# Will this change to a Trainium2 kernel pass its check?

The kernel runs 3 model parts in a row (lintf, moonenc, read2) on the 8 cores of one Trainium2 chip. It is written with Tile and Bass and kept as a source tree under src/, which a build step joins into one file. The check builds it, runs it in the instruction-level simulator with the race detector on, and compares the outputs with a reference. The source before the change passes.

## The change

~~~diff
--- a/src/lintf/layer.py
+++ b/src/lintf/layer.py
@@ -41,7 +41,7 @@
     with exchange.open_(k, 2, t.part[1]) as cc:
         send_tiles(k, cc, t.part[1], t.yq)
 def total(k, t):
-    return other.Total(k, t)
+    other.total(k, t)
 def keep_rows(k, t):
     rows = k.nc.dram_tensor("y0_mine", [96, 1024], BF)
     for y0, cols in zip(t.y0, (slice(0, FIRST), slice(FIRST, WIDTH))):
--- a/src/lintf/plan.py
+++ b/src/lintf/plan.py
@@ -22,7 +22,7 @@
         ("w_dn", "moon", 54912, (128, 4, 1024), BF),
         *((f"h2A{c}", "flip", 32768 + 3072 * c, (128, 8, 2, 96), BF) for c in range(4)),
         ("hidT", "table", 0, (128, 4, 6, 128), BF),
-        ("part0", "flip", 0, (96, 8, 416), BF), ("part1", "flip", 6656, (96, 8, 608), BF),
+        ("part0", "flip", 0, (96, 8, 416), BF), ("part1", "moon", 0, (96, 8, 608), BF),
         ("sT", "live", 0, (128, 6, 2, 256), BF),
         ("qkT", "live", 6144, (128, 3, 768), BF),
         *((f"yp{i}", "live", 2048 * i, (128, 416), BF) for i in range(6)),
@@ -34,7 +34,7 @@
         ("res", "live", 13856, (96, 1024), F32),
         *((f"h2T{c}", "mail", 384 * c, (128, 2, 96), BF) for c in range(4)),
         ("h2", "live", 19616, (96, 1024), BF),
-        ("y0_0", "flip", 16384, (96, 416), BF), ("y0_1", "flip", 17216, (96, 608), BF),
+        ("y0_0", "mail", 0, (96, 416), BF), ("y0_1", "moon", 9984, (96, 608), BF),
     ])
     t.x = [getattr(t, f"x{i}") for i in range(6)]
     t.w = [t.w_q, t.w_k, t.w_v]
--- a/src/lintf/rest.py
+++ b/src/lintf/rest.py
@@ -1,5 +1,5 @@
 from src.common.arena import PSUM
-from src.common.core import counts
+from src.common.core import counts, touch, whole
 from src.common.products import product
 from src.lintf import finish
 from src.lintf.config import FIRST, HALF, TILES
@@ -27,18 +27,15 @@
         done[(k.e3, self.count)] = [t.hidT, t.w_dn, *(t.yq[i] for i in sorted(tiles)), *(k.banks[b] for b in BANKS)]
         if self.x is not None:
             done[(k.e1, 1)] = [self.x, t.y0[0]]
-class Total:
-    def __init__(self, k, t):
-        self.k, self.t = k, t
-    def fill(self):
+def total(k, t):
+    done = {}
+    with k.tc.tile_critical(name="lintf_rest", done=done):
+        touch(k.nc.vector, t.y0[1])
         for h in range(2):
-            finish.total(self.k, self.t, 1, h, BANKS[h]).then_inc(self.k.e2, 1)
-    def after(self):
-        for h in range(2):
-            self.k.nc.vector.wait_ge(self.k.e2, h + 1)
-            finish.add(self.k, self.t, 1, h, BANKS[h]).then_inc(self.k.e3, 1)
-    def end(self, done):
-        k, t = self.k, self.t
-        counts(done, (k.e2, 2))
-        done[(k.e3, 2)] = [t.y0[1], t.part[1], t.res, k.const.ones, k.const.b_mdown, k.const.ident, *(k.banks[b] for b in BANKS)]
+            finish.total(k, t, 1, h, BANKS[h]).then_inc(k.mm, 1)
+            k.nc.vector.wait_ge(k.mm, h + 1)
+            finish.add(k, t, 1, h, BANKS[h]).then_inc(k.mm_d, 1)
+        counts(done, (k.mm, 2))
+        done[(k.mm_d, 2)] = [t.y0[1], t.part[1], t.res, k.const.ones, k.const.b_mdown, k.const.ident, *(k.banks[b] for b in BANKS)]
+        whole(done)
 
--- a/src/moonenc/norm.py
+++ b/src/moonenc/norm.py
@@ -25,8 +25,6 @@
         put.then_inc((k.flip_a, k.flip_d)[g], 1)
     if beside:
         beside.after()
-    else:
-        warm.inline(k, PSUM["idle"], 2)
 def ready(k, left_a, left_d):
     k.nc.tensor.wait_ge(k.flip_a, left_a + 1)
     k.nc.tensor.wait_ge(k.flip_d, left_d + 1)
--- a/src/read2/gate.py
+++ b/src/read2/gate.py
@@ -1,18 +1,22 @@
 from src.common.arena import PSUM
-from src.common import constants, flips
+from src.common import constants, flips, warm
 from src.common.core import Act, Alu, counts, touch, whole
 from src.common.products import product
 from src.read2 import roots
 from src.read2.config import HID, KT, rows_of
-def fold(k, t):
-    done, gain = {}, constants.column(k, "read2_g_m")
-    with k.tc.tile_critical(name="read_fold", done=done):
+class Fold:
+    def __init__(self, k, t):
+        self.k, self.t = k, t
+    def fill(self):
+        warm.inline(self.k, PSUM["idle"], 13)
+    def after(self):
+        k, t, gain = self.k, self.t, constants.column(self.k, "read2_g_m")
         for kk in range(KT):
             n, w = rows_of(kk), t.w_gu[:, kk].rearrange("p j n -> p (j n)")
-            put = k.nc.gpsimd.tensor_scalar(w[:n], w[:n], gain[:n, kk:kk + 1], None, op0=Alu.mult)
-        k.nc.gpsimd.memset(t.hf[:, KT - 1:, :], 0.0).then_inc(k.e0, 1)
-        done[(k.e0, 1)] = [t.w_gu, t.hf, k.const.cols]
-        whole(done)
+            put = k.nc.vector.tensor_scalar(w[:n], w[:n], gain[:n, kk:kk + 1], None, op0=Alu.mult)
+        put.then_inc(k.e3, 1)
+    def end(self, done):
+        done[(self.k.e3, 1)] = [self.t.w_gu, self.k.const.cols]
 def hidden(k, t):
     nc, ps = k.nc, k.banks[PSUM["read.gate"]]
     roots.squares(k, t, t.xA[:])
--- a/src/read2/layer.py
+++ b/src/read2/layer.py
@@ -2,7 +2,7 @@
 from src.common.core import BF
 from src.read2 import enter, gate, gather, merge, readout
 def fold(k, t):
-    gate.fold(k, t)
+    return gate.Fold(k, t)
 def clear(k, t):
     merge.clear(k, t)
 def enter_and_share(k, t, x):
--- a/src/read2/merge.py
+++ b/src/read2/merge.py
@@ -1,15 +1,16 @@
 from src.common.arena import PSUM
 from src.common import flips, softmax, warm
 from src.common.core import Alu, AX, counts, touch, whole
-from src.read2.config import WIDTH
+from src.read2.config import KT, WIDTH
 BANKS = PSUM["read.merge"]
 def clear(k, t):
     done = {}
     with k.tc.tile_critical(name="read_clear", done=done):
         for one in t.oA:
             k.nc.gpsimd.memset(one[:], 0.0)
+        k.nc.gpsimd.memset(t.hf[:, KT - 1:, :], 0.0)
         k.nc.gpsimd.memset(t.stA[:], 1.0).then_inc(k.e0, 1)
-        done[(k.e0, 1)] = [*t.oA, t.stA]
+        done[(k.e0, 1)] = [*t.oA, t.stA, t.hf]
         whole(done)
 def weights(k, t):
     nc = k.nc
--- a/src/schedule.py
+++ b/src/schedule.py
@@ -42,17 +42,17 @@
     moonenc.attend_and_share(k, mt, 0, 4)
     table.run(k, rt, 4)
     moonenc.finish(k, mt, 0, 0, lintf.rest(k, lt, 6))
-    lintf.share_rest(k, lt)
-    n = weights.run("load_table5", n, moonenc_plan.qkvo_loads(mt, ins, 1) + dn1 + tables[:2] + tables[5:], pace=4)
-    moonenc.enter_and_share(k, mt, 1, mt.x, lintf.total(k, lt))
-    y0 = lintf.keep_rows(k, lt)
+    n = weights.run("load_table5", n, moonenc_plan.qkvo_loads(mt, ins, 1) + dn1 + tables[:2], pace=4)
+    moonenc.enter_and_share(k, mt, 1, mt.x)
     table.run(k, rt, 0)
     moonenc.attend_and_share(k, mt, 1, 4)
     table.run(k, rt, 1)
-    moonenc.finish(k, mt, 1, 0)
-    n = weights.run("load_read", n, read2_plan.mlp_loads(rt, ins), pace=5)
-    read2.fold(k, rt)
+    n = weights.run("load_read", n, read2_plan.mlp_loads(rt, ins) + tables[5:], pace=5)
+    moonenc.finish(k, mt, 1, 0, read2.fold(k, rt))
+    lintf.share_rest(k, lt)
     read2.enter_and_share(k, rt, mt.x)
+    lintf.total(k, lt)
+    y0 = lintf.keep_rows(k, lt)
     read2.clear(k, rt)
     moonenc.round_rows(k, mt)
     read2.gate_and_share(k, rt)
~~~

## Review

The diff moves lintf.share_rest and lintf.total in src/schedule.py behind moonenc.finish of layer 1, and gives part1, y0_0 and y0_1 new arenas in src/lintf/plan.py. Which tiles, arenas and offsets does the whole of src/lintf/plan.py declare, and what stands around the two changed hunks?

~~~text
$ cat -n src/lintf/plan.py | sed -n '1,70p'
1	from src.common.core import BF, F32
2	def place(k):
3	    t = k.arena.place_all("lintf", [
4	        *((f"x{i}", "table", 2048 * i, (128, 1024), BF) for i in range(6)),
5	        ("xT", "table", 12288, (128, 8, 768), BF),
6	        *((f"w_{n}", "table", 24576 + 2048 * j, (128, 8, 128), BF) for j, n in enumerate("qkv")),
7	        ("high", "table", 30720, (6, 384), BF),
8	        ("pairs", "table", 31488, (6, 384), BF),
9	        ("rows", "table", 32256, (6, 6, 128), BF),
10	        ("six", "table", 33792, (128, 6, 6), BF),
11	        ("b6", "table", 33888, (128, 8, 6), BF),
12	        ("sel", "table", 34016, (128, 12), BF), ("low", "table", 34048, (6, 1), F32), ("one", "table", 34080, (128, 1), F32),
13	        ("e", "table", 39936, (128, 3, 256), F32),
14	        ("w_g", "table", 43008, (128, 8, 3, 128), BF),
15	        ("qk", "table", 33792 + 320, (128, 3, 384), BF),
16	        ("g_row", "table", 36864, (1, 1024), BF), ("b_row", "table", 50688, (1, 1024), BF), ("b_qkv", "table", 52736, (1, 384), BF),
17	        ("state", "table", 53504, (128, 2, 65), BF),
18	        ("g_cols", "const", 1440, (128, 8), F32),
19	        ("w_o", "flip", 0, (128, 8, 1024), BF),
20	        ("w_up", "flip", 16384, (128, 8, 512), BF),
21	        ("b_up", "flip", 54272, (128, 4), F32),
22	        ("w_dn", "moon", 54912, (128, 4, 1024), BF),
23	        *((f"h2A{c}", "flip", 32768 + 3072 * c, (128, 8, 2, 96), BF) for c in range(4)),
24	        ("hidT", "table", 0, (128, 4, 6, 128), BF),
25	        ("part0", "flip", 0, (96, 8, 416), BF), ("part1", "flip", 6656, (96, 8, 608), BF),
26	        ("sT", "live", 0, (128, 6, 2, 256), BF),
27	        ("qkT", "live", 6144, (128, 3, 768), BF),
28	        *((f"yp{i}", "live", 2048 * i, (128, 416), BF) for i in range(6)),
29	        *((f"yq{i}", "table", 46080 + 1216 * i, (128, 608), BF) for i in range(6)),
30	        ("va", "flip", 51200, (128, 6, 2, 65), BF),
31	        ("mix", "live", 13856, (128, 6, 128), BF),
32	        ("mixT", "mail", 0, (128, 8, 6, 16), BF),
33	        ("mixA", "mail", 1856, (128, 8, 96), BF),
34	        ("res", "live", 13856, (96, 1024), F32),
35	        *((f"h2T{c}", "mail", 384 * c, (128, 2, 96), BF) for c in range(4)),
36	        ("h2", "live", 19616, (96, 1024), BF),
37	        ("y0_0", "flip", 16384, (96, 416), BF), ("y0_1", "flip", 17216, (96, 608), BF),
38	    ])
39	    t.x = [getattr(t, f"x{i}") for i in range(6)]
40	    t.w = [t.w_q, t.w_k, t.w_v]
41	    t.y0 = [t.y0_0, t.y0_1]
42	    t.h2A, t.h2T = [t.h2A0, t.h2A1, t.h2A2, t.h2A3], [t.h2T0, t.h2T1, t.h2T2, t.h2T3]
43	    t.yp, t.yq = ([getattr(t, f"{name}{i}") for i in range(6)] for name in ("yp", "yq"))
44	    t.part = [t.part0, t.part1]
45	    return t
46	def first_loads(t, ins):
47	    rows = [(t.g_row, t.g_row[:], ins["lintf_g_a"].rearrange("(o n) -> o n", o=1)), (t.b_row, t.b_row[:], ins["lintf_b_a"].rearrange("(o n) -> o n", o=1))]
48	    x = [(t.x[i], t.x[i][:], ins["lintf_x"][128 * i:128 * i + 128, :]) for i in range(6)]
49	    w = [(t.w[j], t.w[j][:], ins["lintf_w_" + n].rearrange("(p k) n -> p k n", p=128)) for j, n in enumerate("qkv")]
50	    own = [(t.b_qkv, t.b_qkv[:, 128 * j:128 * j + 128], ins["lintf_b_" + n].rearrange("(o n) -> o n", o=1)) for j, n in enumerate("qkv")]
51	    return [*rows, w[0], w[1], w[2], x[1], x[0], *own, *x[2:]]
52	FIRST_QUEUES = (0, 1, 0, 1, 0, 1) + 8 * (0,)
53	def later_loads(t, ins):
54	    loads = []
55	    for w, n, order, parts in ((t.w_o, "w_o", "(k p)", 4), (t.w_up, "w_mup", "(p k)", 2), (t.w_dn, "w_mdown", "(k p)", 2)):
56	        src = ins["lintf_" + n].rearrange(f"{order} n -> p k n", p=128)
57	        step = src.shape[1] // parts
58	        loads += [(w, w[:, c * step:(c + 1) * step, :], src[:, c * step:(c + 1) * step, :]) for c in range(parts)]
59	    return loads
~~~

The diff reorders calls in src/schedule.py, so the order of every layer and weight load around the hunk decides how long each tile lives. What does src/schedule.py call before and after lintf.share_rest, lintf.total and lintf.keep_rows, and which loads are split into the tables slices?

~~~text
$ cat -n src/schedule.py | sed -n '1,75p'
1	from src.common import constants, core, norms, own, stream
2	from src.lintf import fold
3	from src.lintf import layer as lintf
4	from src.lintf import plan as lintf_plan
5	from src.moonenc import layer as moonenc
6	from src.moonenc import plan as moonenc_plan
7	from src.read2 import layer as read2
8	from src.read2 import plan as read2_plan
9	from src.read2 import table
10	def run(tc, ins, outs):
11	    k = core.Core(tc)
12	    k.const, k.norm, k.own = constants.place(k), norms.place(k), own.place(k)
13	    lt, mt, rt = lintf_plan.place(k), moonenc_plan.place(k), read2_plan.place(k)
14	    with tc.manual_schedule():
15	        program(k, lt, mt, rt, ins, outs)
16	    k.close()
17	def program(k, lt, mt, rt, ins, outs):
18	    weights = stream.Stream(k)
19	    tables = read2_plan.table_loads(rt, ins)
20	    n = weights.run("load_first", 0, lintf_plan.first_loads(lt, ins), queues=lintf_plan.FIRST_QUEUES)
21	    norms.prepare(k)
22	    constants.prepare(k)
23	    fold.selectors(k, lt)
24	    own.prepare(k)
25	    small = constants.late_loads(k.const, ins) + moonenc_plan.angle_loads(mt, ins)
26	    n = weights.run("load_lintf", n, lintf_plan.later_loads(lt, ins) + moonenc_plan.qkvo_loads(mt, ins, 0) + small)
27	    lintf.attend_and_share(k, lt)
28	    constants.turn_late(k)
29	    lintf.fold_up(k, lt, 5)
30	    lintf.project_and_share(k, lt)
31	    moonenc.heads(k, mt)
32	    moonenc.tables(k, mt)
33	    (up0, dn0), (up1, dn1) = (moonenc_plan.mlp_loads(mt, ins, l) for l in range(2))
34	    n = weights.run("load_moon0", n, up0 + dn0 + tables[2:3], pace=1)
35	    lintf.expand_and_share(k, lt, 10)
36	    table.run(k, rt, 2)
37	    lintf.finish(k, lt)
38	    n = weights.run("load_table3", n, tables[3:5], pace=2)
39	    moonenc.enter_and_share(k, mt, 0, lt.y0[0], lintf.rest(k, lt, 0, mt.x))
40	    table.run(k, rt, 3)
41	    n = weights.run("load_moon1", n, up1, pace=3)
42	    moonenc.attend_and_share(k, mt, 0, 4)
43	    table.run(k, rt, 4)
44	    moonenc.finish(k, mt, 0, 0, lintf.rest(k, lt, 6))
45	    lintf.share_rest(k, lt)
46	    n = weights.run("load_table5", n, moonenc_plan.qkvo_loads(mt, ins, 1) + dn1 + tables[:2] + tables[5:], pace=4)
47	    moonenc.enter_and_share(k, mt, 1, mt.x, lintf.total(k, lt))
48	    y0 = lintf.keep_rows(k, lt)
49	    table.run(k, rt, 0)
50	    moonenc.attend_and_share(k, mt, 1, 4)
51	    table.run(k, rt, 1)
52	    moonenc.finish(k, mt, 1, 0)
53	    n = weights.run("load_read", n, read2_plan.mlp_loads(rt, ins), pace=5)
54	    read2.fold(k, rt)
55	    read2.enter_and_share(k, rt, mt.x)
56	    read2.clear(k, rt)
57	    moonenc.round_rows(k, mt)
58	    read2.gate_and_share(k, rt)
59	    table.run(k, rt, 5)
60	    read2.sum_and_share(k, rt)
61	    halves = [(y0[:, 512 * c:512 * c + 512], outs[0][:, 512 * c:512 * c + 512]) for c in range(2)]
62	    read2.read_and_share(k, rt, halves, (mt.y1[:], outs[1]), 7)
63	    read2.finish(k, rt, outs[2], 30)
~~~

src/lintf/plan.py line 29 places yq at table 46080 + 1216*i, and part1, y0_0, y0_1 leave flip for moon 0, mail 0, moon 9984; src/schedule.py now uses yq after the layer 1 loads and table.run 0 and 1. Which tiles of src/read2/plan.py lie in table, moon and mail, and which loads are tables[:2], tables[5:] and mlp_loads?

~~~text
$ cat -n src/read2/plan.py | sed -n '1,75p'
1	from src.common.core import BF, F32
2	from src.read2.config import GROUP, GROUPS, PAIRS
3	def place(k):
4	    t = k.arena.place_all("read", [
5	        *((f"tab{q}", "table", 9216 * q, (128, 8, 576), BF) for q in range(PAIRS)),
6	        *((f"wide{q}", "flip", 9216 * q, (128, 4, 1024), BF) for q in range(PAIRS)),
7	        *((f"last{q}", "flip", 9216 * q + 8192, (128, 512), BF) for q in range(PAIRS)),
8	        ("P", "moon", 0, (128, 3, 512), BF),
9	        ("PT", "moon", 3072, (128, 3, 4, 128), BF),
10	        ("acc", "moon", 6144, (128, 576), F32),
11	        ("o", "mail", 0, (128, 576), BF),
12	        ("st", "mail", 1152, (128, 2), F32),
13	        ("diag", "moon", 9600, (128, 8, 128), BF),
14	        ("w_gu", "moon", 16640, (128, 5, 2, 192), BF),
15	        ("w_dn", "moon", 20480, (96, 2, 640), BF),
16	        ("x2", "moon", 23040, (16, 640), BF),
17	        ("sg", "moon", 24320, (128, 192), F32),
18	        ("hid", "moon", 25088, (128, 192), BF),
19	        ("hidT", "moon", 25472, (96, 2, 128), BF),
20	        ("xT", "mail", 1664, (128, 5, 16), BF),
21	        ("xA", "mail", 1856, (128, 8, 5, 16), BF),
22	        ("xK", "moon", 27424, (128, 5, 128), BF),
23	        ("sq", "moon", 28704, (128, 5, 128), BF),
24	        ("yT", "mail", 0, (128, 8, 5, 16), BF),
25	        ("yA", "moon", 31264, (128, 8, 5, 16), BF),
26	        ("z", "moon", 32544, (128, 5, 16), F32),
27	        ("zT", "mail", 1664, (128, 5, 16), BF),
28	        ("hA", "mail", 1856, (128, 8, 5, 16), BF),
29	        ("hf", "moon", 34304, (128, 6, 128), BF),
30	        ("mx", "moon", 35840, (128, GROUPS), F32),
31	        ("sums", "moon", 35904, (128, GROUPS), F32),
32	        ("neg", "moon", 35968, (128, 4), F32),
33	        ("alpha", "moon", 36000, (128, 4), F32),
34	        ("wt", "moon", 36128, (128, 8), F32),
35	        ("all", "moon", 36160, (128, 8), F32),
36	        ("tiny", "moon", 36192, (128, 4), F32),
37	        ("ms", "moon", 36224, (128, 1), F32),
38	        ("rstd", "moon", 36256, (128, 1), F32),
39	        *((f"oA{g}", "moon", 41600 + 2304 * g, (128, 2, 576), BF) for g in range(4)),
40	        ("stA", "moon", 50816, (128, 8, 2), F32),
41	        ("res", "mail", 0, (128, 576), BF),
42	    ])
43	    t.oA = [getattr(t, f"oA{g}") for g in range(4)]
44	    for name in ("tab", "wide", "last"):
45	        setattr(t, name, [getattr(t, f"{name}{q}") for q in range(PAIRS)])
46	    return t
47	def mlp_loads(t, ins):
48	    out = []
49	    for j, n in enumerate(("w_gate", "w_up")):
50	        src = ins["read2_" + n]
51	        out.append((t.w_gu, t.w_gu[:, :4, j, :], src[:512].rearrange("(k p) n -> p k n", p=128)))
52	        out.append((t.w_gu, t.w_gu[:64, 4, j, :], src[512:]))
53	    src = ins["read2_w_down"].rearrange("(k p) n -> p k n", p=96)
54	    return out + [(t.w_dn, t.w_dn[:, :, :576], src), (t.w_dn, t.w_dn[:, :, 576:], src[:, :, 512:])]
55	def table_loads(t, ins):
56	    rows = 2 * GROUP
57	    return [(t.tab[q], t.tab[q][:], ins["read2_table"][rows * q:rows * q + rows].rearrange("(p b) n -> p b n", p=128)) for q in range(PAIRS)]
~~~

src/read2/plan.py places tab{q} at table 9216*q, so tab5 begins at 46080, the same byte as yq0 of src/lintf/plan.py line 29, and src/schedule.py now loads tables[5:] in load_read ahead of lintf.share_rest. The module src.common.stream issues these loads. How does Stream.run issue a load, on which queue, and what does it wait for?

~~~text
$ cat -n src/common/stream.py | sed -n '1,60p'
1	from src.common.core import whole
2	RING = 16
3	class Stream:
4	    def __init__(self, k):
5	        self.k = k
6	        self.ring = [k.tc.alloc_semaphore(f"load{r}") for r in range(RING)]
7	    def run(self, name, first, loads, pace=0, queues=(0,)):
8	        k, done = self.k, {}
9	        with k.tc.tile_critical(name=name, done=done):
10	            if pace:
11	                k.nc.sync.wait_ge(k.pace, pace)
12	            for n, (tensor, dst, src) in enumerate(loads):
13	                slot, turn = (first + n) % RING, n // RING
14	                queue = (k.nc.sync, k.nc.scalar)[queues[n % len(queues)]]
15	                if turn:
16	                    queue.wait_ge(self.ring[slot], 16 * turn)
17	                queue.dma_start(out=dst, in_=src).then_inc(self.ring[slot], 16)
18	                done[(self.ring[slot], 16 * turn + 16)] = [tensor]
19	            whole(done)
20	        return first + len(loads)
~~~

src/common/stream.py lines 9-18 show a load inside a tile_critical, waiting for k.pace and a ring slot and naming its tensor in done; those lines show no wait for yq. Both plans place their tiles through place_all. Does the arena that src.common.arena, imported in the diff, defines make the tile framework order two tiles at the same bytes, and how is an overwritten tile told apart?

~~~text
$ cat -n src/common/arena.py | sed -n '1,80p'
1	from concourse import mybir
2	BF, F32 = mybir.dt.bfloat16, mybir.dt.float32
3	SIZE = {BF: 2, F32: 4}
4	REGIONS = {
5	    "const": (0, 6400),
6	    "mail": (6400, 3392),
7	    "moon": (9792, 66560),
8	    "table": (76352, 55296),
9	    "flip": (131648, 55296),
10	    "live": (186944, 25888),
11	}
12	TOTAL = 212832
13	BANKS, PAIRED = 8, 4
14	PSUM = {
15	    "lintf.flip": (0, 1),
16	    "lintf.sums": (5, 6, 7, 5),
17	    "lintf.qkv": (2, 3), "lintf.heads": 5,
18	    "lintf.rows": 4,
19	    "lintf.scores": 6, "lintf.state": 7,
20	    "lintf.mix": (0, 1, 0),
21	    "lintf.project": (0, 1), "lintf.norm2": (2, 3),
22	    "lintf.up": (0, 1, 2, 3, 4, 5, 6, 7), "lintf.down": (0, 1, 2, 3),
23	    "lintf.finish": 0, "lintf.rest": (1, 6),
24	    "moon.angles": 5, "moon.norm": (7, 5), "moon.k_q": (0, 2), "moon.v": (4, 5), "moon.heads": (3, 6),
25	    "moon.scores": (0, 1),
26	    "moon.rows": 4, "moon.by_token": 7, "moon.weights": (5, 6),
27	    "moon.mix": (7, 0, 2),
28	    "moon.project": 0, "moon.up": (1, 2, 3), "moon.down": 4,
29	    "read.enter": 0, "read.gate": 0, "read.roots": (1, 5), "read.hid": 2, "read.down": (3, 4),
30	    "read.logits": (0, 1, 2, 3), "read.flip": (4, 5), "read.out": (6, 7), "read.merge": (0, 4),
31	    "table": (0, 1, 2, 3),
32	    "idle": 6,
33	}
34	class Arena:
35	    def __init__(self, nc):
36	        self.nc, self.base, self.placed = nc, -(-nc.sbuf_base // 32) * 32, {}
37	        self.slab = nc.sbuf_tensor("slab", [128, TOTAL // 4], F32)
38	        self.slab.__enter__()
39	    def close(self):
40	        self.slab.__exit__(None, None, None)
41	    def place(self, name, region, at, shape, dtype):
42	        first, size = REGIONS[region]
43	        need = SIZE[dtype]
44	        for n in shape[1:]:
45	            need *= n
46	        assert at % 32 == 0 and at + need <= size, f"{name}: {at} + {need} bytes in {region} ({size})"
47	        assert name not in self.placed, name
48	        self.placed[name] = self.nc.alloc_sbuf_tensor_at(name, list(shape), dtype, offset=self.base + first + at)
49	        return self.placed[name]
50	    def place_all(self, prefix, rows):
51	        out = type(prefix, (), {})()
52	        for name, region, at, shape, dtype in rows:
53	            setattr(out, name, self.place(f"{prefix}_{name}", region, at, shape, dtype))
54	        return out
~~~

src/common/arena.py lines 41-49 check bounds and names and place each tensor at a fixed slab address; those lines show no ordering of overlaps. yq0 and tab5 then share bytes from table 46080. The diff uses whole, touch and counts from src.common.core, and src/common/stream.py uses whole; both fill a dict named done. What do these helpers order, and is k.pace set up there?

~~~text
$ cat -n src/common/core.py | sed -n '1,80p'
1	from concourse import mybir
2	from src.common import arena
3	BF, F32 = mybir.dt.bfloat16, mybir.dt.float32
4	Act, Alu, AX = mybir.ActivationFunctionType, mybir.AluOpType, mybir.AxisListType
5	EVENTS = (
6	    "stat", "rsq", "shift", "scaled",
7	    "flip", "flip_a", "flip_d",
8	    "mm", "mm_a", "mm_d",
9	    "low", "exp", "top",
10	    "val", "val_a",
11	    "score", "score_a", "score_d",
12	    "pv", "pv_d", "pv_a",
13	    "e0", "e1", "e2", "e3",
14	)
15	class Core:
16	    def __init__(self, tc):
17	        self.tc, self.nc = tc, tc.nc
18	        nc = self.nc
19	        self.arena = arena.Arena(nc)
20	        self.pairs = [nc.alloc_psum_tensor(f"pair{b}", [128, 1024], F32) for b in range(arena.PAIRED // 2)]
21	        single = [nc.alloc_psum_tensor(f"bank{b}", [128, 512], F32) for b in range(arena.PAIRED, arena.BANKS)]
22	        self.banks = [pair[:, 512 * h:512 * h + 512] for pair in self.pairs for h in range(2)] + [one[:] for one in single]
23	        for name in EVENTS:
24	            setattr(self, name, tc.alloc_semaphore(name))
25	        self.pace = tc.alloc_semaphore("pace")
26	    def half(self, b):
27	        return self.banks[b].bitcast(BF)
28	    def close(self):
29	        self.arena.close()
30	def counts(done, *pairs):
31	    for event, count in pairs:
32	        done.setdefault((event, count), [])
33	def whole(done):
34	    for event, tensors in done.items():
35	        handles = {str(one.name): one for one in (getattr(t, "tensor", t) for t in tensors)}
36	        done[event] = [one[:] for one in handles.values()]
37	def touch(engine, *tensors):
38	    engine.clobber_nop([engine.lower_ap(getattr(t, "tensor", t)[:]) for t in tensors])
~~~

src/common/core.py lines 30-38 show that counts and whole name semaphore counts and whole tensors in done and that touch records an engine write; line 25 allocates k.pace, not its increments. This look follows yq, part1, y0 and pace from the diff. Which lines in src/ read or write yq, y0 and part, and which increment k.pace?

~~~text
$ grep -rnE '\.yq|\.y0\b|\.part\b|pace\b.*inc|k\.pace|self\.pace|inc.*pace' src
src/schedule.py:39:    moonenc.enter_and_share(k, mt, 0, lt.y0[0], lintf.rest(k, lt, 0, mt.x))
src/common/core.py:25:        self.pace = tc.alloc_semaphore("pace")
src/common/stream.py:11:                k.nc.sync.wait_ge(k.pace, pace)
src/moonenc/outproj.py:9:    nc.tensor.nop().then_inc(k.pace, 1)
src/moonenc/attend.py:27:                k.nc.tensor.nop().then_inc(k.pace, 1)
src/lintf/layer.py:27:    with exchange.open_(k, 2, t.part[0]) as cc:
src/lintf/layer.py:29:        send_tiles(k, cc, t.part[0], t.yp)
src/lintf/layer.py:41:    with exchange.open_(k, 2, t.part[1]) as cc:
src/lintf/layer.py:42:        send_tiles(k, cc, t.part[1], t.yq)
src/lintf/layer.py:47:    for y0, cols in zip(t.y0, (slice(0, FIRST), slice(FIRST, WIDTH))):
src/lintf/mlp.py:46:                k.nc.tensor.nop().then_inc(k.pace, 1)
src/lintf/plan.py:41:    t.y0 = [t.y0_0, t.y0_1]
src/lintf/plan.py:43:    t.yp, t.yq = ([getattr(t, f"{name}{i}") for i in range(6)] for name in ("yp", "yq"))
src/lintf/plan.py:44:    t.part = [t.part0, t.part1]
src/lintf/rest.py:19:            k.nc.scalar.copy(t.yq[i][:, HALF * h:HALF * h + HALF], bank).then_inc(k.e3, 1)
src/lintf/rest.py:22:            self.k.nc.scalar.copy(self.x[:], self.t.y0[0][:]).then_inc(self.k.e1, 1)
src/lintf/rest.py:27:        done[(k.e3, self.count)] = [t.hidT, t.w_dn, *(t.yq[i] for i in sorted(tiles)), *(k.banks[b] for b in BANKS)]
src/lintf/rest.py:29:            done[(k.e1, 1)] = [self.x, t.y0[0]]
src/lintf/rest.py:43:        done[(k.e3, 2)] = [t.y0[1], t.part[1], t.res, k.const.ones, k.const.b_mdown, k.const.ident, *(k.banks[b] for b in BANKS)]
src/lintf/finish.py:12:    parts = [(k.const.ident[:OWN, :OWN], t.part[c][:, r, mine]) for r in range(8)]
src/lintf/finish.py:16:    return k.nc.vector.tensor_tensor(t.y0[c][:, mine], k.banks[bank][:OWN, :mine.stop - mine.start], t.res[:, cols], op=Alu.add)
src/lintf/finish.py:20:        touch(k.nc.vector, t.y0[0])
src/lintf/finish.py:22:        k.nc.tensor.nop().then_inc(k.pace, 1)
src/lintf/finish.py:26:        done[(k.mm_d, 1)] = [t.y0[0], t.part[0], t.res, k.const.ones, k.const.b_mdown, k.const.ident, k.banks[BANK]]
~~~

That list shows yq read in src/lintf/layer.py line 42 and written in rest.py line 19, y0_0 in use from finish.py line 20 to keep_rows, and k.pace incremented in mlp.py 46, finish.py 22, attend.py 27 and outproj.py 9. src/schedule.py imports src/moonenc/plan.py. Which moonenc tiles lie at mail 0 to 832, moon 0 to 11200, or in w_gu's moon 16640 to 20480?

~~~text
$ cat -n src/moonenc/plan.py | sed -n '1,75p'
1	from src.common.core import BF, F32
2	from src.moonenc.config import KP
3	def place(k):
4	    rows = [(f"w_{n}{l}", "moon", 3328 * j, (KP, 4, 416), BF) for j, n in enumerate("qkv") for l in range(2)]
5	    rows += [(f"w_o{l}", "moon", 9984, (52, 8, 416), BF) for l in range(2)]
6	    for l in range(2):
7	        at = 16640 + 24960 * l
8	        rows += [
9	            (f"w_up{l}", "moon", at, (KP + 1, 4, 1664), BF),
10	            (f"w_dn{l}", "moon", at + 13312, (128, 13, 416), BF),
11	            (f"b_dn{l}", "moon", at + 24128, (1, 416), BF),
12	        ]
13	    return k.arena.place_all("moon", rows + [
14	        ("pT", "live", 0, (128, 4608), BF),
15	        ("turn", "live", 0, (96, 4, 8, 16, 2), F32),
16	        ("out", "live", 4096, (52, 8, 3, 96), BF),
17	        ("vB", "live", 4608, (52, 768), BF),
18	        ("gT", "live", 0, (128, 13, 96), BF),
19	        ("got", "live", 17952, (128, 8, 3, 96), BF),
20	        ("kB", "flip", 51200, (128, 768), BF),
21	        ("qB", "flip", 52736, (128, 768), BF),
22	        ("V", "flip", 54304, (128, 6, 53), BF),
23	        ("mix", "live", 9216, (128, 6, 52), BF),
24	        ("mixT", "live", 9856, (52, 8, 96), BF),
25	        ("hd_k", "live", 9216, (96, 8, 52), BF),
26	        ("hd_q", "live", 10048, (96, 8, 52), BF),
27	        ("mixA", "live", 11392, (52, 8, 96), BF),
28	        ("h", "live", 12928, (96, 416), BF),
29	        ("hT", "live", 24896, (128, 4, 96), BF),
30	        ("x", "live", 22848, (96, 416), F32),
31	        ("nm", "live", 24512, (128, 6), BF),
32	        ("inv", "live", 24544, (128, 6), F32),
33	        ("tab", "live", 24576, (96, 2, 16, 2), F32),
34	        ("raw", "live", 22848, (128, 6, 2, 16), BF),
35	        ("y1", "live", 12928, (96, 416), BF),
36	    ])
37	def weight(t, name, l):
38	    return getattr(t, f"{name}{l}")
39	def qkvo_loads(t, ins, l):
40	    out = []
41	    for n in "kqv":
42	        w = weight(t, f"w_{n}", l)
43	        out.append((w, w[:], ins[f"moonenc_w_{n}"][l].rearrange("(p k) n -> p k n", p=KP)))
44	    w = weight(t, "w_o", l)
45	    return out + [(w, w[:], ins["moonenc_w_o"][l].rearrange("(h e) n -> e h n", h=8))]
46	def mlp_loads(t, ins, l):
47	    up, dn, bd = (weight(t, n, l) for n in ("w_up", "w_dn", "b_dn"))
48	    return [
49	        (up, up[:KP], ins["moonenc_w_up"][l].rearrange("(p k) n -> p k n", p=KP)),
50	        (up, up[KP:, 3, :], ins["moonenc_b_up"][l].rearrange("(o n) -> o n", o=1)),
51	    ], [
52	        (dn, dn[:], ins["moonenc_w_down"][l].rearrange("(k p) n -> p k n", p=128)),
53	        (bd, bd[:], ins["moonenc_b_down"][l].rearrange("(o n) -> o n", o=1)),
54	    ]
55	def angle_loads(t, ins):
56	    return [(t.raw, t.raw[:, :, j, :], ins[n].rearrange("(i p) n -> p i n", p=128)) for j, n in enumerate(("moonenc_cos", "moonenc_sin"))]
~~~

src/moonenc/plan.py shows no mail tile, w_q1, w_k1, w_v1 at moon 0, 3328, 6656, w_o1 at 9984 and w_up0 at 16640, so part1, y0_1 and w_gu overlap those. Open hazards are those overlaps, pace 5, e3 and tab5 over yq. Which lines of lib/concourse order tile_critical by overlapping bytes, and which report a stale tensor?

~~~text
$ grep -rnE 'def tile_critical|overlap|[Ss]tale|another tensor|uninit|def clobber_nop|RaceDetect|race_detect.*(def|class)' lib/concourse
(library or docs, not printed)
~~~

The grep named lib/concourse/tile_rust.pyi line 849 for tile_critical and line 941 for overlaps; it did not show which bytes are compared. The tab5 load and the yq read in src/lintf/layer.py line 42 hang on that. Does the stub say how a tile_critical orders a block against earlier accesses to overlapping memory and against its done entries?

~~~text
$ cat -n lib/concourse/tile_rust.pyi | sed -n '845,924p'
(library or docs, not printed)
~~~

The tile_rust.pyi stub gives tile_critical's signature with done but does not say how overlapping bytes are ordered, so that question stays open. The yq read is in src/lintf/layer.py lines 41-42, after load_read in the new src/schedule.py. Does send_tiles really copy out of yq, on which engine's queue, and how does it let part1 be filled?

~~~text
$ cat -n src/lintf/layer.py | sed -n '1,56p'
1	from src.common import exchange, warm
2	from src.common.core import BF, whole
3	from src.lintf import attend, fold, mlp, outproj
4	from src.lintf import finish as last
5	from src.lintf import rest as other
6	from src.lintf.config import FIRST, WIDTH
7	def attend_and_share(k, t):
8	    attend.run(k, t)
9	    with exchange.open_(k, 1, t.mixA) as cc:
10	        gain = exchange.scatter(cc, 0, t.mixA[:], t.mixT[:].rearrange("p s i a -> p s (i a)"), "R p S t -> S p R t")
11	        exchange.arrived(cc, 0, gain, t.mixA)
12	def fold_up(k, t, idle):
13	    done = {}
14	    with k.tc.tile_critical(name="lintf_fold", done=done):
15	        warm.inline(k, 3, idle)
16	        fold.up(k, t)
17	        fold.up_uses(k, t, done)
18	        whole(done)
19	def project_and_share(k, t):
20	    with exchange.open_(k, 5, *t.h2A) as cc:
21	        outproj.run(k, t)
22	        gains = {c: exchange.gather(cc, c, t.h2A[c][:], t.h2T[c][:], "R p k t -> S p R k t", sent=4) for c in mlp.ORDER}
23	        for c in mlp.ORDER:
24	            exchange.arrived(cc, c, gains[c], t.h2A[c])
25	        exchange.left(k, cc, 4, 4, *t.h2T)
26	def expand_and_share(k, t, idle):
27	    with exchange.open_(k, 2, t.part[0]) as cc:
28	        mlp.run(k, t, idle)
29	        send_tiles(k, cc, t.part[0], t.yp)
30	def send_tiles(k, cc, part, tiles):
31	    gain = 0
32	    for i, rows in enumerate(tiles):
33	        gain += exchange.scatter(cc, 0, part[16 * i:16 * i + 16], rows[:], "R (S a) n -> S a R n", sent=1)
34	    exchange.arrived(cc, 0, gain, part)
35	    exchange.left(k, cc, 1, len(tiles), *tiles)
36	def finish(k, t):
37	    last.first(k, t)
38	def rest(k, t, first, x=None):
39	    return other.Groups(k, t, first, x)
40	def share_rest(k, t):
41	    with exchange.open_(k, 2, t.part[1]) as cc:
42	        send_tiles(k, cc, t.part[1], t.yq)
43	def total(k, t):
44	    return other.Total(k, t)
45	def keep_rows(k, t):
46	    rows = k.nc.dram_tensor("y0_mine", [96, 1024], BF)
47	    for y0, cols in zip(t.y0, (slice(0, FIRST), slice(FIRST, WIDTH))):
48	        k.nc.sync.dma_start(out=rows[:, cols], in_=y0[:])
49	    return rows
~~~

src/lintf/layer.py lines 33 and 42 show send_tiles scattering each yq row tile through exchange.scatter, so yq is really read after load_read in program order; the queue was not shown there. Does the collective opened by src/common/exchange.py order that scatter with the tab5 load, and on which engine does it issue? Pace 5 and e3 were not yet worked through.

~~~text
$ cat -n src/common/exchange.py | sed -n '1,70p'
1	from concourse import mybir
2	from concourse.replica_groups import get_cc_xor_peer_info
3	CORES = [list(range(8))]
4	BITS = mybir.dt.uint16
5	def open_(k, sems, *buffers):
6	    return k.tc.collective(replica_groups=CORES, shared_outs=[b[:] for b in buffers], sems=sems)
7	def gather(cc, n, into, source, pattern, sent=None):
8	    return cc.remote_dma_broadcast_einops(into, source, remote_sem=cc.sems[n], repeat=pattern, local_sem=cc.sems[sent] if sent else None)
9	def scatter(cc, n, into, source, pattern, sent=None):
10	    return cc.remote_dma_broadcast_einops(into, source, remote_sem=cc.sems[n], rearrange=pattern, local_sem=cc.sems[sent] if sent else None)
11	def to_first(k, cc, *sends):
12	    peers = {}
13	    for arm in k.tc.SwitchCoreId([mybir.EngineType.Pool]):
14	        rank = arm.logical % 8
15	        for r in range(8):
16	            peers[r] = get_cc_xor_peer_info(arm.logical - rank + r, r, node_id_4=arm.node_id_4)
17	        mine = peers[rank]
18	        for sems, buffers, source in sends:
19	            group = 8 // len(buffers)
20	            cc.remote_dma(buffers[rank // group][:, rank % group].bitcast(BITS), source[:].bitcast(BITS), remote_sem=cc.sems[sems[rank // group]],
21	                          pid=mine.peer_pid, routing_id=mine.peer_routing_id, dma_engine_mask=mine.peer_dma_mask)
22	        if rank == 0:
23	            for sems, buffers, _ in sends:
24	                group = 8 // len(buffers)
25	                for g, (n, buffer) in enumerate(zip(sems, buffers)):
26	                    gain = sum(peers[r].peer_dma_mask.bit_count() for r in range(group * g, group * g + group))
27	                    cc.wait_inc(cc.sems[n], gain, acquire=[buffer[:]])
28	def arrived(cc, n, gain, *buffers):
29	    cc.wait_inc(cc.sems[n], gain, acquire=[b[:] for b in buffers])
30	def left(k, cc, n, sends, *sources):
31	    cc.wait_inc(cc.sems[n], sends * k.nc.gpsimd.remote_dma_broadcast_local_sem_inc, acquire_for_writing=[s[:] for s in sources],
32	                block_collective=True)
33	def release(cc, n, *buffers):
34	    return cc.remote_sem_update_broadcast(cc.sems[n], release=[b[:] for b in buffers]).ins.remote_sem_inc()
35	def credited(cc, n, gain):
36	    cc.wait_inc(cc.sems[n], gain, block_collective=True)
37	def rows_in_pieces(k, cc, first, slot, pieces, other, room):
38	    views = [view(slot, source) for source, _ in pieces]
39	    arrived(cc, first, gather(cc, first, views[0], pieces[0][0], "R p n -> S R p n"), slot)
40	    beside = view(room, other[0])
41	    arrived(cc, first + 1, gather(cc, first + 1, beside, other[0], "R p n -> S R p n"), room)
42	    store_rows(k, views[0], pieces[0][1])
43	    credit = release(cc, first + 2, slot)
44	    store_rows(k, beside, other[1])
45	    credited(cc, first + 2, credit)
46	    arrived(cc, first + 3, gather(cc, first + 3, views[1], pieces[1][0], "R p n -> S R p n"), slot)
47	    store_rows(k, views[1], pieces[1][1])
48	def view(slot, source):
49	    rows, width = source.shape
50	    return slot.rearrange("r n -> (r n)")[:8 * rows * width].rearrange("(r p n) -> r p n", r=8, p=rows)
51	def store_rows(k, every, out):
52	    rows = out.rearrange("(i r a) n -> i r a n", i=6, r=8)
53	    for i in range(6):
54	        k.nc.sync.dma_start(out=rows[i], in_=every[:, 16 * i:16 * i + 16, :])
~~~

src/common/exchange.py lines 9-10 and 28-32 show the yq scatter as a remote DMA in a collective, with wait_inc calls for arrival and send counts; these lines show no wait that puts it ahead of tab5; its engine and the framework's overlap rule were not shown. Pace 5 and e3 stay open. Does the check read yq after tab5 has taken its bytes?

## Verdict

1. The change moves lintf.share_rest from ahead of load_table5 to behind load_read, and tables[5:] into load_read.
2. src/lintf/plan.py line 29 puts yq0 to yq5 at table 46080 + 1216*i, src/read2/plan.py line 5 puts tab5 at 9216*5 = 46080, and tab5 takes 8*576*2 = 9216 bytes, so it covers each yq.
3. Before, share_rest sent yq (src/lintf/layer.py 41-42) ahead of the tab5 load in program order. Now src/common/stream.py lines 10-17 wait for pace and ring counts, not for the send, and the load stands first. The scatter then sends table bytes as yq. If nothing ordered load and send it would be a data race; likely the framework orders overlapping bytes in program order, which gives a stale read.
4. part1 at moon 0 to 9728 lies on w_q1, w_k1, w_v1, and y0_1 at moon 9984 on w_o1 (src/moonenc/plan.py 4-5), likely used up by moonenc.finish 1. y0_0 at mail 0 meets no moonenc tile; read2's o and yT there are likely later.
5. w_gu at moon 16640 lies on w_up0, likely finished with.
6. Open: pace 5 (src/moonenc/attend.py 27 and outproj.py 9 increment it) and e3 in the beside critical were not worked through; deadlock weighs less.
7. The heaviest risk is step 3, which comes out as a read of bytes now owned by tab5.

Forecast: bad read.

## The check

~~~text
tile_stack_lintf_moonenc_read2.py: 48 modules, 2018 lines
E   concourse.bass_interp.WorkerFailure: Worker process crashed during simulation: 2 (exit code 1)
E   Worker 2 raised RuntimeError: Attempt to read data for sbuf tensor timed_kernel/lintf_yq0_154 (id: 67) accessed memory that's potentially conflicting with
E     - timed_kernel/read_tab5_213 (debug: Some(OpDebugInfo(OpDebugInfoData { op_name: None, tensorizer_id: None, filename: Some("tile_stack_lintf_moonenc_read2.py"), lineno: Some(51), bass_funcname: Some("common_arena__Arena.place"), kernel_name: Some("test_tile_stack_lintf_moonenc_read2:timed_kernel"), 
E    [len(self.mem_ids) = 175]
E   caused by RuntimeError: in instruction I-2929: OpDebugInfo(OpDebugInfoData { op_name: None, tensorizer_id: None, filename: Some("tile_stack_lintf_moonenc_read2.py"), lineno: Some(384), bass_funcname: Some("common_exchange__scatter"), kernel_name: Some("test_tile_stack_lintf_moonenc_read2:timed_kernel"), 
1 failed
~~~

## Finding the cause

The output names lintf_yq0 as the tensor read in common_exchange__scatter at instruction I-2929 and read_tab5 as the tensor that holds the bytes, which answers that the read of yq came after tab5. Which other workers, tensors or instructions does check.log report, and does it name a second conflict?

~~~text
$ grep -rnE 'Worker [0-9]+ raised|conflicting|timed_kernel/|caused by|Race|deadlock|WorkerFailure' check.log
33:RuntimeError: Attempt to read data for sbuf tensor timed_kernel/lintf_yq0_154 (id: 67) accessed memory that's potentially conflicting with
49:E   concourse.bass_interp.WorkerFailure: Worker process crashed during simulation: 2 (exit code 1)
50:E   Worker 2 raised RuntimeError: Attempt to read data for sbuf tensor timed_kernel/lintf_yq0_154 (id: 67) accessed memory that's potentially conflicting with
51:E     - timed_kernel/read_tab5_213 (debug: Some(OpDebugInfo(OpDebugInfoData { op_name: None, tensorizer_id: None, filename: Some("tile_stack_lintf_moonenc_read2.py"), lineno: Some(51), bass_funcname: Some("common_arena__Arena.place"), kernel_name: Some("test_tile_stack_lintf_moonen
53:E   caused by RuntimeError: in instruction I-2929: OpDebugInfo(OpDebugInfoData { op_name: None, tensorizer_id: None, filename: Some("tile_stack_lintf_moonenc_read2.py"), lineno: Some(384), bass_funcname: Some("common_exchange__scatter"), kernel_name: Some("test_tile_stack_lintf_moo
~~~

check.log lines 33-53 name worker 2 and the single pair yq0 and tab5, no second conflict. One possible cure is to load tab5 after lintf.share_rest and leave the other loads and the order of calls as they are. Which calls of the changed src/schedule.py stand between load_read and table.run(k, rt, 5)?

~~~text
$ cat -n src/schedule.py | sed -n '36,64p'
36	    table.run(k, rt, 2)
37	    lintf.finish(k, lt)
38	    n = weights.run("load_table3", n, tables[3:5], pace=2)
39	    moonenc.enter_and_share(k, mt, 0, lt.y0[0], lintf.rest(k, lt, 0, mt.x))
40	    table.run(k, rt, 3)
41	    n = weights.run("load_moon1", n, up1, pace=3)
42	    moonenc.attend_and_share(k, mt, 0, 4)
43	    table.run(k, rt, 4)
44	    moonenc.finish(k, mt, 0, 0, lintf.rest(k, lt, 6))
45	    n = weights.run("load_table5", n, moonenc_plan.qkvo_loads(mt, ins, 1) + dn1 + tables[:2], pace=4)
46	    moonenc.enter_and_share(k, mt, 1, mt.x)
47	    table.run(k, rt, 0)
48	    moonenc.attend_and_share(k, mt, 1, 4)
49	    table.run(k, rt, 1)
50	    n = weights.run("load_read", n, read2_plan.mlp_loads(rt, ins) + tables[5:], pace=5)
51	    moonenc.finish(k, mt, 1, 0, read2.fold(k, rt))
52	    lintf.share_rest(k, lt)
53	    read2.enter_and_share(k, rt, mt.x)
54	    lintf.total(k, lt)
55	    y0 = lintf.keep_rows(k, lt)
56	    read2.clear(k, rt)
57	    moonenc.round_rows(k, mt)
58	    read2.gate_and_share(k, rt)
59	    table.run(k, rt, 5)
60	    read2.sum_and_share(k, rt)
61	    halves = [(y0[:, 512 * c:512 * c + 512], outs[0][:, 512 * c:512 * c + 512]) for c in range(2)]
62	    read2.read_and_share(k, rt, halves, (mt.y1[:], outs[1]), 7)
63	    read2.finish(k, rt, outs[2], 30)
~~~

The place for a later tab5 load depends on who else uses the sync queue and which pace counts remain. Which lines of src/ wait or issue on nc.sync, and where do the k.pace increments and the beside calls of moonenc stand?

~~~text
$ grep -rnE 'nc\.sync|k\.pace|beside|else k\.nc|tensor_tab|\.tab\[|RING' src
src/common/stream.py:2:RING = 16
src/common/stream.py:6:        self.ring = [k.tc.alloc_semaphore(f"load{r}") for r in range(RING)]
src/common/stream.py:11:                k.nc.sync.wait_ge(k.pace, pace)
src/common/stream.py:13:                slot, turn = (first + n) % RING, n // RING
src/common/stream.py:14:                queue = (k.nc.sync, k.nc.scalar)[queues[n % len(queues)]]
src/common/exchange.py:40:    beside = view(room, other[0])
src/common/exchange.py:41:    arrived(cc, first + 1, gather(cc, first + 1, beside, other[0], "R p n -> S R p n"), room)
src/common/exchange.py:44:    store_rows(k, beside, other[1])
src/common/exchange.py:54:        k.nc.sync.dma_start(out=rows[i], in_=every[:, 16 * i:16 * i + 16, :])
src/moonenc/norm.py:5:def run(k, t, x, gain, l, flipped, left_a, left_d, idle, beside=None):
src/moonenc/norm.py:11:    if beside:
src/moonenc/norm.py:12:        beside.fill()
src/moonenc/norm.py:26:    if beside:
src/moonenc/norm.py:27:        beside.after()
src/moonenc/tail.py:5:def run(k, t, l, idle, beside=None):
src/moonenc/tail.py:13:        mlp.run(k, t, l, beside)
src/moonenc/tail.py:20:        if beside:
src/moonenc/tail.py:21:            beside.end(done)
src/moonenc/layer.py:8:def enter_and_share(k, t, l, rows, beside=None):
src/moonenc/layer.py:10:        enter.run(k, t, l, rows, beside)
src/moonenc/layer.py:18:def finish(k, t, l, idle, beside=None):
src/moonenc/layer.py:19:    tail.run(k, t, l, idle, beside)
src/moonenc/mlp.py:19:def run(k, t, l, beside):
src/moonenc/mlp.py:21:    norm.run(k, t, t.x[:], "moonenc_g_m", l, 0, 0, 0, 13, beside)
src/moonenc/enter.py:30:        table = t.tab[:, j:j + 1].rearrange("p o d e -> p o (d e)").to_broadcast(shape)
src/moonenc/enter.py:52:def run(k, t, l, rows, beside=None):
src/moonenc/enter.py:58:        norm.run(k, t, rows[:, :WIDTH], "moonenc_g_a", l, 0, 0, 0, 12, beside)
src/moonenc/enter.py:80:        if beside:
src/moonenc/enter.py:81:            beside.end(done)
src/moonenc/outproj.py:9:    nc.tensor.nop().then_inc(k.pace, 1)
src/moonenc/prepare.py:12:        nc.scalar.copy(t.tab[:], src).then_inc(k.mm_a, 1)
src/moonenc/attend.py:27:                k.nc.tensor.nop().then_inc(k.pace, 1)
src/read2/readout.py:71:            put = k.nc.tensor.matmul(k.banks[bank][:, :cols.stop - cols.start], t.PT[:, n % 3, v, :], t.tab[q][:, 4 * g + v, cols],
src/read2/plan.py:57:    return [(t.tab[q], t.tab[q][:], ins["read2_table"][rows * q:rows * q + rows].rearrange("(p b) n -> p b n", p=128)) for q in range(PAIRS)]
src/read2/table.py:8:        put = k.nc.tensor.transpose(bank[:, 128 * kk:128 * kk + 128], t.tab[q][:, b, 128 * kk:128 * kk + 128], k.const.ident[:])
src/read2/table.py:20:            put = nc.tensor.transpose(bank[64 * g:64 * g + 64, 128 * b:128 * b + 128], t.tab[q][:, 4 * g + b, 512:], k.const.ident[:])
src/read2/table.py:32:        done[(k.flip_a, 5)] = [t.tab[q], k.const.ident, t.wide[q], t.last[q], *b[base:base + 4]]
src/lintf/layer.py:48:        k.nc.sync.dma_start(out=rows[:, cols], in_=y0[:])
src/lintf/mlp.py:46:                k.nc.tensor.nop().then_inc(k.pace, 1)
src/lintf/finish.py:22:        k.nc.tensor.nop().then_inc(k.pace, 1)
~~~

The grep shows moonenc tail.py line 13 passing beside to mlp.run and line 21 calling beside.end, and outproj.py line 9 incrementing k.pace; schedule lines 50-52 stand load_read ahead of share_rest. Before a patch, does the tail critical of layer 1 name the idle bank and the e3 count, so that read2.fold's work there is covered?

~~~text
$ cat -n src/moonenc/tail.py | sed -n '1,30p'
1	from src.common import norms, warm
2	from src.common.core import counts, touch, whole
3	from src.moonenc import mlp, outproj
4	from src.moonenc.plan import weight
5	def run(k, t, l, idle, beside=None):
6	    done, c, b = {}, k.const, k.banks
7	    with k.tc.tile_critical(name=f"moon_tail{l}", done=done):
8	        touch(k.nc.vector, t.x, t.h, t.hT)
9	        touch(k.nc.scalar, t.hT, t.gT)
10	        touch(k.nc.gpsimd, k.norm.root)
11	        warm.inline(k, 4, idle)
12	        outproj.run(k, t, l)
13	        mlp.run(k, t, l, beside)
14	        more = norms.finish(k, done, 1)
15	        counts(done, (k.flip, 2), (k.flip_a, 1), (k.flip_d, 1), (k.mm, 5), (k.mm_a, 3))
16	        done[(k.mm, 1)] = [weight(t, "w_o", l)]
17	        done[(k.mm_d, 2)] = [
18	            t.x, t.h, t.hT, t.mixA, t.gT, *(weight(t, n, l) for n in ("w_up", "w_dn", "b_dn")), c.ident, c.late_f, c.ones, *b, *more,
19	        ]
20	        if beside:
21	            beside.end(done)
22	        whole(done)
~~~

tail.py lines 15-21 list the counts and tensors in done and call beside.end. src/moonenc/norm.py lines 11-27 call beside.fill and beside.after, which for read2.fold runs warm.inline and the w_gu scaling. What do those lines and the norm's own semaphores do around the two calls?

~~~text
$ cat -n src/moonenc/norm.py | sed -n '1,40p'
1	from src.common.arena import PSUM
2	from src.common import constants, flips, norms, warm
3	from src.moonenc.config import EPS, KP, KT, OWN
4	BANKS = PSUM["moon.norm"]
5	def run(k, t, x, gain, l, flipped, left_a, left_d, idle, beside=None):
6	    nc = k.nc
7	    gains = constants.column(k, gain, 4 * l)
8	    norms.stats(k, 0, x, OWN, EPS)
9	    norms.shift(k, 0, OWN)
10	    norms.scale(k, 0, t.h[:], x, OWN, nc.vector)
11	    if beside:
12	        beside.fill()
13	    else:
14	        warm.inline(k, PSUM["idle"], idle)
15	    nc.tensor.wait_ge(k.scaled, 1)
16	    for g in range(2):
17	        nc.tensor.wait_ge((k.flip_a, k.flip_d)[g], (left_a, left_d)[g])
18	        blocks = [t.h[:, n::KT] for n in (2 * g, 2 * g + 1)]
19	        flips.flip(k, BANKS[g], blocks, OWN).then_inc(k.flip, 1)
20	        engine = (nc.scalar, nc.vector)[g]
21	        engine.wait_ge(k.flip, flipped + g + 1)
22	        for j in range(2):
23	            n = 2 * g + j
24	            put = flips.gain_out(engine, t.hT[:KP, n, :], k.half(BANKS[g])[:KP, j * OWN:(j + 1) * OWN], gains[:KP, n:n + 1])
25	        put.then_inc((k.flip_a, k.flip_d)[g], 1)
26	    if beside:
27	        beside.after()
28	def ready(k, left_a, left_d):
29	    k.nc.tensor.wait_ge(k.flip_a, left_a + 1)
30	    k.nc.tensor.wait_ge(k.flip_d, left_d + 1)
~~~

src/moonenc/attend.py line 27 increments k.pace, and load_read waits for pace 5 on the sync queue. Under which condition does attend.py increment it?

~~~text
$ cat -n src/moonenc/attend.py | sed -n '1,50p'
1	from src.common import warm
2	from src.common.core import counts, touch, whole
3	from src.moonenc import scores, weigh
4	def run(k, t, l, idle):
5	    done = {}
6	    with k.tc.tile_critical(name=f"moon_attend{l}", done=done):
7	        touch(k.nc.vector, t.qB, t.nm, t.mix, t.inv)
8	        touch(k.nc.scalar, t.V, t.pT, t.mixT)
9	        touch(k.nc.gpsimd, t.kB, t.vB)
10	        scores.order_queries(k, t)
11	        scores.order(k, t)
12	        warm.inline(k, 4, idle)
13	        tensor(k, t, l)
14	        vector(k, t)
15	        scalar(k, t)
16	        finish(k, t, done)
17	        whole(done)
18	def tensor(k, t, l):
19	    order = ("s0 s1 x t0 s2 v t1 s3 w0 t2 s4 w1 w2 t3 s5 w3 m0 t4 w4 w5 m1 t5 w6 w7 m2 m3 w8 f0 m4 f1 m5 f2").split()
20	    steps = {"s": scores.multiply, "t": scores.flip, "w": weigh.multiply, "m": weigh.values, "f": weigh.flip}
21	    for step in order:
22	        if step == "v":
23	            weigh.flip_values(k, t)
24	        elif step == "x":
25	            warm.inline(k, weigh.UNITS[1], 2)
26	            if l == 0:
27	                k.nc.tensor.nop().then_inc(k.pace, 1)
28	        else:
29	            steps[step[0]](k, t, int(step[1:]))
30	def vector(k, t):
31	    for i in range(7):
32	        if i < 6:
33	            scores.maximum(k, t, i)
34	        if i:
35	            scores.keep(k, t, i - 1)
36	    for g in range(3):
37	        weigh.divide(k, t, g)
38	def scalar(k, t):
39	    weigh.keep_values(k, t)
40	    for n in range(weigh.COUNT):
41	        weigh.exp(k, t, n)
42	    for g in range(3):
43	        weigh.keep(k, t, g)
44	def finish(k, t, done):
45	    counts(done, (k.e0, 1), (k.e1, 2), (k.score, 6), (k.score_d, 6), (k.low, 6), (k.flip, 4), (k.flip_d, 6), (k.mm, weigh.COUNT), (k.exp, weigh.COUNT),
46	           (k.pv, 3), (k.pv_d, 3))
47	    done[(k.flip_a, 4)] = [t.mixT, t.got, t.qB, t.kB, t.vB, t.nm, t.mix, t.inv, t.V, t.pT, k.const.ident, *k.banks]
~~~

attend.py line 26 limits its k.pace increment to layer 0, so the fifth comes from outproj.py line 9 inside moon_tail1; tail.py lines 17-19 name every bank and line 21 calls beside.end. norm.py line 12 calls beside.fill, which holds the warm.inline of read2.fold. Which src/read2 lines write diag, o, yT or xT, the tiles near y0_0, y0_1 and part1?

~~~text
$ grep -rnE 't\.diag|t\.o\b|t\.yT|t\.xT|t\.P\b|t\.PT|t\.acc|t\.st\b|def ' src/read2
src/read2/config.py:9:def rows_of(kk):
src/read2/layer.py:4:def fold(k, t):
src/read2/layer.py:6:def clear(k, t):
src/read2/layer.py:8:def enter_and_share(k, t, x):
src/read2/layer.py:11:        gain = exchange.gather(cc, 0, t.xA[:], t.xT[:], "R p k a -> S p R k a")
src/read2/layer.py:13:def gate_and_share(k, t):
src/read2/layer.py:16:        gain = exchange.scatter(cc, 0, t.yA[:], t.yT[:], "R p S k a -> S p R k a")
src/read2/layer.py:18:def sum_and_share(k, t):
src/read2/layer.py:23:def read_and_share(k, t, halves, other, idle):
src/read2/layer.py:28:        exchange.to_first(k, cc, ((4,), (t.stA,), t.st), (range(5, 5 + len(t.oA)), t.oA, t.o))
src/read2/layer.py:29:def finish(k, t, out, idle):
src/read2/readout.py:7:def chunk_of(n):
src/read2/readout.py:9:def order(k, t):
src/read2/readout.py:19:def logits(k, t, n):
src/read2/readout.py:31:def maximum(k, t, n):
src/read2/readout.py:34:def negate(k, t, c):
src/read2/readout.py:42:def factor(k, t, c):
src/read2/readout.py:45:def exp(k, t, n):
src/read2/readout.py:50:    softmax.weights(k, t.P[:, n % 3, :], k.banks[LOGITS[n % 4]], t.rstd[:], t.neg[:, c:c + 1], t.sums[:, n:n + 1]).then_inc(k.exp, 1)
src/read2/readout.py:51:def flip(k, t, n):
src/read2/readout.py:56:        put = k.nc.tensor.transpose(k.half(FLIP[n % 2])[:, 128 * v:128 * v + 128], t.P[:, n % 3, 128 * v:128 * v + 128], k.const.ident[:])
src/read2/readout.py:58:def keep(k, t, n):
src/read2/readout.py:62:    k.nc.vector.tensor_copy(t.PT[:, n % 3].rearrange("p v t -> p (v t)"), k.half(FLIP[n % 2])[:, :512]).then_inc(k.flip_d, 1)
src/read2/readout.py:63:def read(k, t, n):
src/read2/readout.py:71:            put = k.nc.tensor.matmul(k.banks[bank][:, :cols.stop - cols.start], t.PT[:, n % 3, v, :], t.tab[q][:, 4 * g + v, cols],
src/read2/readout.py:74:def total(k, t, c):
src/read2/readout.py:81:        put = nc.vector.scalar_tensor_tensor(t.st[:, 1:2], t.st[:, 1:2], t.alpha[:, c:c + 1], t.tiny[:, c:c + 1], op0=Alu.mult, op1=Alu.add)
src/read2/readout.py:83:        put = nc.vector.tensor_reduce(t.st[:, 1:2], new, axis=AX.X, op=Alu.add)
src/read2/readout.py:85:        put = nc.vector.tensor_scalar(t.st[:, 0:1], t.neg[:, c:c + 1], -1.0, None, op0=Alu.mult)
src/read2/readout.py:87:def merge(k, t, c):
src/read2/readout.py:91:        src, dst = k.banks[bank][:, :cols.stop - cols.start], (t.o if last else t.acc)[:, cols]
src/read2/readout.py:93:            put = nc.vector.scalar_tensor_tensor(dst, t.acc[:, cols], t.alpha[:, c:c + 1], src, op0=Alu.mult, op1=Alu.add)
src/read2/readout.py:98:def run(k, t, idle):
src/read2/readout.py:101:        touch(k.nc.vector, t.xK, t.hf, t.mx, t.neg, t.PT, t.acc, t.o)
src/read2/readout.py:102:        touch(k.nc.scalar, t.sq, t.P, t.sums, t.alpha)
src/read2/readout.py:123:def step(k, t, n):
src/read2/readout.py:148:def finish(k, t, done):
src/read2/readout.py:152:    done[(k.val, 4)] = [t.st]
src/read2/readout.py:154:        t.o, t.hA, t.xK, t.hf, *t.wide, *t.last, *t.tab, t.mx, t.neg, t.P, t.PT, t.sums, t.alpha, t.acc, t.tiny, k.const.cols, k.const.ident, *b, *more,
src/read2/roots.py:4:def squares(k, t, x):
(78 lines in all)
~~~

Those src/read2 lines put o, P, PT and acc in readout.py, behind lintf.keep_rows in schedule.py lines 55-62; the printed part showed no writer of diag. tab5's readers, table.run 5 and readout.py line 71, come after share_rest too. Does the kernel pass when tab5 is loaded by a block of its own directly after share_rest?

The message names lintf_yq0, read by common_exchange__scatter in worker 2, and read_tab5, which holds its bytes. src/lintf/plan.py line 29 puts yq0 at table 46080 and src/read2/plan.py line 5 puts tab5 at 9216*5 = 46080. lintf.rest at src/schedule.py line 44 fills the last yq; load_read at line 50 then loads tables[5:] once k.pace is 5; lintf.share_rest at line 52 scatters yq afterwards, from bytes last written through tab5. The change set this off by moving share_rest from ahead of load_table5 to line 52 while attaching tables[5:] to load_read at line 50. Before, share_rest stood ahead of the load of tab5.

~~~diff
--- a/src/schedule.py
+++ b/src/schedule.py
@@ -47,9 +47,10 @@
     table.run(k, rt, 0)
     moonenc.attend_and_share(k, mt, 1, 4)
     table.run(k, rt, 1)
-    n = weights.run("load_read", n, read2_plan.mlp_loads(rt, ins) + tables[5:], pace=5)
+    n = weights.run("load_read", n, read2_plan.mlp_loads(rt, ins), pace=5)
     moonenc.finish(k, mt, 1, 0, read2.fold(k, rt))
     lintf.share_rest(k, lt)
+    n = weights.run("load_tab5", n, tables[5:])
     read2.enter_and_share(k, rt, mt.x)
     lintf.total(k, lt)
     y0 = lintf.keep_rows(k, lt)
~~~

The kernel likely passes: tab5 is written only after the yq sends of lintf.share_rest have left, and its readers in table.run 5 and the readout follow. The remaining risk is that the later placement of part1, y0_0 or y0_1 shows a second conflict hidden until now.

~~~text
tile_stack_lintf_moonenc_read2.py: 48 modules, 2019 lines
Relative error of output 0 in the simulator: 2.978e-03
Relative error of output 1 in the simulator: 3.474e-03
Relative error of output 2 in the simulator: 1.018e-02
1 passed
~~~

The fix was run again with one part left out at a time (lines of the changed kernel):
- src/schedule.py:50: needed; without it: E   concourse.bass_interp.WorkerFailure: Worker process crashed during simulation: 3 (exit code 1), 5 (exit code 1), 8 (exit code 1)
- src/schedule.py:53: needed; without it: E   concourse.bass_interp.WorkerFailure: Worker process crashed during simulation: 1 (exit code 1), 2 (exit code 1), 3 (exit code 1), 4 (exit code 1), 5 (exit code 1), 6 (exit code 1), 7 (exit code 1)

## Why

In src/lintf/plan.py line 29, yq0 to yq5 lie in table from byte 46080 on; in src/read2/plan.py line 5, tab5 begins at 9216*5 = 46080 and covers them. The change loaded tables[5:] in load_read (src/schedule.py line 50), ahead of lintf.share_rest at line 52, which still had to scatter yq. Worker 2 raised in common_exchange__scatter: it read lintf_yq0 and the message named read_tab5 as conflicting. The patch moved only the load of tab5, into a block of its own directly after share_rest, and passed. Leaving out either edit crashed workers again, but those printed lines name no tile and isolate nothing further. In these runs, the version whose single load of tab5 followed share_rest in program order passed, and the one that loaded it ahead of share_rest failed.

Read before the verdict: src/lintf/plan.py:1-70, src/schedule.py:1-75, src/read2/plan.py:1-75, src/common/stream.py:1-60, src/common/arena.py:1-80, src/common/core.py:1-80, src/moonenc/plan.py:1-75, lib/concourse/tile_rust.pyi:845-924, src/lintf/layer.py:1-56, src/common/exchange.py:1-70.
